# Will this change to a Trainium2 kernel pass its check?

The kernel runs 3 model parts in a row (ditl, mixerb, mamba370) on the 8 cores of one Trainium2 chip. It is written with Tile and Bass and kept as a source tree under src/, which a build step joins into one file. The check builds it, runs it in the instruction-level simulator with the race detector on, and compares the outputs with a reference. The source before the change passes.

## The change

~~~diff
--- a/src/common/memory_map.py
+++ b/src/common/memory_map.py
@@ -124,14 +124,17 @@
 _put("rst2", [128, 32], F32, "msum", "msum")
 _put("tmp2", [128, 8, 32], F32, "msum", "msum")
 _put("y2", [128, 8, 32], BF16, "msum", "end")
-_put("y2_rows", [128, 2, 1024], BF16, "end", "end", at=BUFFERS["w_o"][0])
+for _n in ("00", "01", "10", "11"):
+    _put("y2_rows" + _n, [128, 512], BF16, "end", "end", at=BUFFERS["w_o"][0] if _n == "00" else None)
 _put("mod_all_a", [128, 8, 16], F32, "boot", "end", at=166_400)
 _put("mod_all_b", [128, 8, 32], F32, "boot", "end")
 for _h in "ba":
     _put("mix_all_" + _h, [128, 8, 32], BF16, "boot", "end")
     _put("h2_all_" + _h, [128, 8, 8, 32], BF16, "boot", "end")
     _put("part_all_" + _h, [128, 8, 8, 32], BF16, "boot", "end")
-    _put("y0_all_" + _h, [128, 8, 8, 32], BF16, "boot", "end")
+_put("y0_all_a", [128, 8, 8, 32], BF16, "boot", "end")
+_put("y0_all_b", [128, 8, 6, 32], BF16, "boot", "end")
+_put("y0_rest_b", [128, 8, 2, 32], BF16, "boot", "end")
 _put("stat_all", [1, 2, 8, 32], F32, "boot", "end")
 _put("rms_all", [1, 1, 8, 32], F32, "boot", "end")
 _put("partm_all", [128, 8, 6, 32], BF16, "boot", "end")
--- a/src/common/mlp.py
+++ b/src/common/mlp.py
@@ -18,26 +18,26 @@
         last = max(m for m in range(len(made)) if banks[m] // 2 == pair)
         sec.free(made[last], prog.banks.pair(pair))
     return made
-def down_parts(prog, sec, w, hid, part, made, banks, whole=None, free=()):
+def down_parts(prog, sec, w, hid, part, made, groups, whole=None, free=()):
     nc, pe, act, dve = prog.nc, prog.pe, prog.act, prog.dve
-    tiles, last = part.shape[2], hid.shape[1] - 1
+    last = hid.shape[1] - 1
     for m in range(last + 1):
         pe.after(made[m] if made else None)
-        for i in range(tiles // 2):
+        for i, (bank, tiles) in enumerate(groups):
             if m == 0 and i < len(free):
                 pe.after(free[i])
-            out = prog.banks.f32(banks[i])
-            for ft in (2 * i, 2 * i + 1):
-                inst = nc.tensor.matmul(out[:, ft % 2 * N : (ft % 2 + 1) * N], w[:, m, ft * 128 : (ft + 1) * 128], hid[:, m, :],
-                                        start=m == 0 and ft % 2 == 0, stop=m == last, skip_group_check=True)
+            out = prog.banks.f32(bank)
+            for k, ft in enumerate(tiles):
+                inst = nc.tensor.matmul(out[:, k * N : (k + 1) * N], w[:, m, ft * 128 : (ft + 1) * 128], hid[:, m, :],
+                                        start=m == 0 and k == 0, stop=m == last, skip_group_check=True)
             if m < last:
                 continue
             ready = pe.up(inst)
-            src = out[:, 0 : 2 * N].rearrange("p (f r t) -> p f r t", f=2, r=8)
-            dst = part[:, :, 2 * i : 2 * i + 2, :].rearrange("p r f t -> p f r t")
+            src = out[:, 0 : len(tiles) * N].rearrange("p (f r t) -> p f r t", f=len(tiles), r=8)
+            dst = part[:, :, tiles[0] : tiles[-1] + 1, :].rearrange("p r f t -> p f r t")
             lane = (dve, act)[i % 2]
             lane.after(ready)
             lane.up(nc.vector.tensor_copy(dst, src) if lane is dve else nc.scalar.copy(dst, src))
-            sec.hold(lane, prog.banks.pair(banks[i] // 2), whole or part)
+            sec.hold(lane, prog.banks.pair(bank // 2), whole or part)
     sec.hold(pe, w, hid)
 
--- a/src/common/names.py
+++ b/src/common/names.py
@@ -3,7 +3,7 @@
     "mix_b": "mix_all_b", "mix_a": "mix_all_a",
     "h2_b": "h2_all_b", "h2_a": "h2_all_a",
     "part_b": "part_all_b", "part_a": "part_all_a",
-    "y0_b": "y0_all_b", "y0_a": "y0_all_a",
+    "y0_b": "y0_all_b", "y0_rest": "y0_rest_b", "y0_a": "y0_all_a",
     "stat0": "stat_all", "partm0": "partm_all", "x2": "x2_all",
     "stat1": "stat_all", "partm1": "partm_all", "y1": "y1_all",
     "rms": "rms_all", "partu": "partu_all", "y2": "h2_all_a",
--- a/src/common/store.py
+++ b/src/common/store.py
@@ -1,21 +1,29 @@
-def turn_tile(prog, bank, every, j, tiles):
-    for ft in range(tiles):
+def turn_tile(prog, bank, parts, j):
+    for i, (every, ft) in enumerate((p, ft) for p in parts for ft in range(p.shape[2])):
         for q in range(4):
-            inst = prog.nc.tensor.transpose(bank[32 * q : 32 * q + 32, ft * 128 : (ft + 1) * 128], every[:, 4 * j + q, ft, :], prog.sb("ident")[:])
+            inst = prog.nc.tensor.transpose(bank[32 * q : 32 * q + 32, i * 128 : (i + 1) * 128], every[:, 4 * j + q, ft, :], prog.sb("ident")[:])
     return inst
-def turn_rows(prog, sec, every, tiles, rows, banks, lanes):
+def turn_rows(prog, sec, parts, rows, banks, lanes):
     nc, pe = prog.nc, prog.pe
-    copied = []
+    width = rows.shape[2]
     for j in range(2):
         bank = prog.banks.b16(banks[j])
-        m = pe.up(turn_tile(prog, bank, every, j, tiles))
-        lane, src = lanes[j], bank[:, 0 : tiles * 128]
+        m = pe.up(turn_tile(prog, bank, parts, j))
+        lane, src = lanes[j], bank[:, 0:width]
         lane.after(m)
         m = lane.up(nc.vector.tensor_copy(rows[:, j, :], src) if lane is prog.dve else nc.scalar.copy(rows[:, j, :], src))
         sec.free(m, rows, prog.banks.pair(banks[j] // 2))
-        copied.append(m)
-    sec.hold(pe, every, prog.sb("ident"))
-    return copied
+    sec.hold(pe, prog.sb("ident"), *parts)
+def turn_columns(prog, sec, every, j, half, rows, bank, lane):
+    nc, pe, out = prog.nc, prog.pe, prog.banks.b16(bank)
+    for ft in range(4):
+        for q in range(4):
+            inst = nc.tensor.transpose(out[32 * q : 32 * q + 32, ft * 128 : (ft + 1) * 128], every[:, 4 * j + q, 4 * half + ft, :], prog.sb("ident")[:])
+    m = pe.up(inst)
+    sec.free(m, every, prog.sb("ident"))
+    lane.after(m)
+    m = lane.up(nc.vector.tensor_copy(rows[:], out[:, 0:512]) if lane is prog.dve else nc.scalar.copy(rows[:], out[:, 0:512]))
+    sec.free(m, rows, prog.banks.pair(bank // 2))
 def rows_out(prog, out, first, rows):
     dst = out[first : first + 256, :].rearrange("(j p) f -> p j f", p=128)
     prog.nc.sync.dma_start(out=dst, in_=rows[:])
--- a/src/ditl/attention.py
+++ b/src/ditl/attention.py
@@ -1,4 +1,3 @@
-from src.common import warm
 from src.common.softmax import exponentials, row_max
 from src.ditl import mix, mod, own, qkv
 UNITS = [(qt, head) for qt in (2, 3, 0, 1) for head in (0, 1)]
@@ -11,7 +10,7 @@
     st, ident = sb("stat2"), sb("ident")
     exp, turned, copied, valued = {}, {}, {}, {}
     with prog.section("attention") as sec:
-        sec.hold(pe, sb("qT"), sb("kT"), sb("val"), ident, sb("zeros"))
+        sec.hold(pe, sb("qT"), sb("kT"), sb("val"), ident)
         sec.hold(dve, st)
         mixed = mix.Mixer(prog, sec, UNITS)
         for u in range(DEPTH):
@@ -46,7 +45,6 @@
     rows = slice(64 * head, 64 * head + 64)
     scores, neg_max = prog.banks.f32(S_BANKS[u % 3]), st[:, NEG_MAX + u : NEG_MAX + u + 1]
     pe.after(exp.get(u - 3))
-    warm.fill(prog, scores, 1 if u < DEPTH else 2)
     m = pe.up(nc.tensor.matmul(scores, sb("qT")[rows, qt * 128 : (qt + 1) * 128], sb("kT")[rows, :], start=True, stop=True))
     m = row_max(prog, scores, neg_max, m)
     act.after(turned.get(u - 4))
--- a/src/ditl/ffn.py
+++ b/src/ditl/ffn.py
@@ -4,13 +4,13 @@
 from src.common.elementwise import along
 from src.ditl.config import B_UP, FT, OWN
 ALU = mybir.AluOpType
-UP_BANKS, DOWN_BANKS = (0, 1, 2, 3), (4, 5, 6, 7)
+UP_BANKS, DOWN = (0, 1, 2, 3), ((4, (0, 1)), (5, (2, 3)), (6, (4, 5)), (7, (6, 7)))
 def up(prog, half):
     sb, h2, hid = prog.sb, prog.sb("h2_all_" + half), prog.sb("hid_" + half)
     with prog.section("ffn_up_" + half) as sec:
         tables.load(prog, "gelu")
         if half == "b":
-            warm.keep(prog, sec, DOWN_BANKS[0], 10)
+            warm.keep(prog, sec, DOWN[0][0], 10)
         up_gelu(prog, sec, sb("w_up"), [h2[:, :, ft, :] for ft in range(FT)], hid, sb("col_a")[:, B_UP : B_UP + 4], UP_BANKS)
         if half == "a":
             tables.load(prog, "exp")
@@ -20,7 +20,7 @@
     nc, sb, pool = prog.nc, prog.sb, prog.pool
     hid, x1 = sb("hid_" + half), sb("x1_" + half)
     with prog.section("ffn_down_" + half) as sec:
-        down_parts(prog, sec, sb("w_dn"), hid, sb("part_" + half), None, DOWN_BANKS)
+        down_parts(prog, sec, sb("w_dn"), hid, sb("part_" + half), None, DOWN)
         m = pool.up(nc.gpsimd.tensor_tensor(x1[:], x1[:], along(sb("gated")[:, 1, :], OWN), ALU.add))
         sec.free(m, x1, sb("gated"))
 
--- a/src/ditl/output.py
+++ b/src/ditl/output.py
@@ -1,9 +1,9 @@
 from src.common.store import rows_out, turn_rows
-from src.ditl.config import FT
 BANKS = (6, 7)
 def store(prog, half):
     rows = prog.sb("y0_rows_" + half)
     with prog.section("y0_rows_" + half) as sec:
-        turn_rows(prog, sec, prog.sb("y0_all_" + half), FT, rows, BANKS, (prog.act, prog.dve))
+        parts = [prog.sb(n) for n in (("y0_all_b", "y0_rest_b") if half == "b" else ("y0_all_a",))]
+        turn_rows(prog, sec, parts, rows, BANKS, (prog.act, prog.dve))
     rows_out(prog, prog.outs[0], 256 if half == "b" else 0, rows)
 
--- a/src/mamba370/config.py
+++ b/src/mamba370/config.py
@@ -13,7 +13,7 @@
 U_BANKS = (3, 4, 5, 6)
 GATE_BANK = 7
 CONV_BANKS = (0, 1, 4, 5)
-RUN_BANK, DECAY_BANKS, LINK_BANK, TURN_BANK, MIX_BANKS = 1, (2, 3), 6, 4, (0, 1)
-OUT_BANKS, SS_BANK, SUM_BANK = (2, 3, 5, 7), 6, 2
+RUN_BANK, DECAY_BANKS, LINK_BANK, TURN_BANK, MIX_BANKS = 6, (2, 3), 6, 4, (0, 1)
+OUT, SS_BANK, SUM_BANK = ((2, (0, 1)), (3, (2, 3)), (5, (4, 5)), (7, (6, 7))), 6, 2
 WARM_BANK = 4
 
--- a/src/mamba370/decay.py
+++ b/src/mamba370/decay.py
@@ -1,34 +1,31 @@
 from concourse import mybir
 from src.mamba370.config import A_LOG, DECAY_BANKS, DT_BANK, DT_BIAS, HEADS, RUN_BANK
 ALU, ACTF = mybir.AluOpType, mybir.ActivationFunctionType
-def dt(prog, sec, ready):
+def exponent(prog, sec, *ready):
     nc, sb, act, dve = prog.nc, prog.sb, prog.act, prog.dve
-    pre, low, dts, a, parts, rate = (sb(n) for n in ("dt_pre", "dt_low", "dt", "a", "a_parts", "rate"))
-    src, heads = prog.banks.f32(DT_BANK), sb("heads")
-    rated = act.up(nc.scalar.activation(rate[:], heads[:, A_LOG : A_LOG + HEADS], ACTF.Exp))
+    pre, low, src, heads = sb("dt_pre"), sb("dt_low"), prog.banks.f32(DT_BANK), sb("heads")
+    act.up(nc.scalar.activation(sb("rate")[:], heads[:, A_LOG : A_LOG + HEADS], ACTF.Exp))
     dve.after(*ready)
     for j in range(2):
         m = dve.up(nc.vector.scalar_tensor_tensor(pre[:, j, :], src[:, j * HEADS : (j + 1) * HEADS], sb("tok")[:, j : j + 1],
                                                   heads[:, DT_BIAS : DT_BIAS + HEADS], ALU.mult, ALU.add))
-    read = m
     dve.after(m)
-    m = dve.up(nc.vector.tensor_scalar(low[:], pre[:], -1.0, None, ALU.mult))
-    dve.after(m)
+    dve.after(dve.up(nc.vector.tensor_scalar(low[:], pre[:], -1.0, None, ALU.mult)))
     m = dve.up(nc.vector.tensor_tensor(low[:], low[:], pre[:], ALU.min))
     act.after(m)
     act.after(act.up(nc.scalar.activation(low[:], low[:], ACTF.Exp)))
-    m = act.up(nc.scalar.activation(low[:], low[:], ACTF.Ln, bias=1.0))
-    dve.after(m)
-    m_dt = dve.up(nc.vector.scalar_tensor_tensor(dts[:], pre[:], 0.0, low[:], ALU.max, ALU.add))
-    dve.after(m_dt, rated)
-    m = dve.up(nc.vector.scalar_tensor_tensor(a[:], dts[:], -1.0, rate[:].unsqueeze(1).to_broadcast([128, 2, HEADS]), ALU.mult, ALU.mult))
-    dve.after(m)
-    m = dve.up(nc.vector.tensor_copy(parts[:, 0], a[:]))
-    dve.after(m)
-    m = dve.up(nc.vector.tensor_tensor(parts[:, 1], a[:], parts[:, 0], ALU.subtract))
     sec.hold(act, heads)
     sec.hold(dve, heads)
-    return m_dt, m, read
+    return act.up(nc.scalar.activation(low[:], low[:], ACTF.Ln, bias=1.0))
+def dt(prog, softplus):
+    nc, sb, dve = prog.nc, prog.sb, prog.dve
+    dts, a, parts = sb("dt"), sb("a"), sb("a_parts")
+    dve.after(softplus)
+    m_dt = dve.up(nc.vector.scalar_tensor_tensor(dts[:], sb("dt_pre")[:], 0.0, sb("dt_low")[:], ALU.max, ALU.add))
+    dve.after(m_dt)
+    dve.after(dve.up(nc.vector.scalar_tensor_tensor(a[:], dts[:], -1.0, sb("rate")[:].unsqueeze(1).to_broadcast([128, 2, HEADS]), ALU.mult, ALU.mult)))
+    dve.after(dve.up(nc.vector.tensor_copy(parts[:, 0], a[:])))
+    return m_dt, dve.up(nc.vector.tensor_tensor(parts[:, 1], a[:], parts[:, 0], ALU.subtract))
 def runs(prog, sec, ready, bank_free):
     nc, sb, pe, dve = prog.nc, prog.sb, prog.pe, prog.dve
     parts, step, out = sb("a_parts"), sb("steps"), prog.banks.f32(RUN_BANK)
--- a/src/mamba370/layer.py
+++ b/src/mamba370/layer.py
@@ -8,18 +8,22 @@
         warm.keep(prog, sec, GATE_BANK, 20)
         m_rst, m_tok = norm.roots(prog, sec)
         m_dt = proj.dt(prog, sec)
-        u = {tile: proj.u_tile(prog, tile) for tile in (GET, PUT, VAL, VAL + 1)}
+        u = {GET: proj.u_tile(prog, GET), PUT: proj.u_tile(prog, PUT)}
+        softplus = decay.exponent(prog, sec, m_dt, m_tok)
+        tables.load(prog, "silu")
+        ub = {GET: proj.scale_u(prog, GET, u[GET], m_rst), PUT: proj.scale_u(prog, PUT, u[PUT])}
+        silu = {}
+        for tile, other in ((GET, VAL), (PUT, VAL + 1)):
+            u[other] = proj.u_tile(prog, other)
+            silu[tile] = conv.silu(prog, tile, conv.convolve(prog, tile, (ub[tile], m_rst)))
         gates = proj.gates(prog)
-        m_dt, m_parts, dt_read = decay.dt(prog, sec, (m_dt, m_tok))
-        tables.load(prog, "silu")
-        ub = {GET: proj.scale_u(prog, GET, u[GET], m_rst)}
-        m_neg = decay.runs(prog, sec, m_parts, m_tok)
-        ub |= {tile: proj.scale_u(prog, tile, u[tile]) for tile in (PUT, VAL, VAL + 1)}
+        m_dt, m_parts = decay.dt(prog, softplus)
+        ub |= {tile: proj.scale_u(prog, tile, u[tile]) for tile in (VAL, VAL + 1)}
+        for tile in (VAL, VAL + 1):
+            silu[tile] = conv.silu(prog, tile, conv.convolve(prog, tile, (ub[tile],)))
+        m_neg = decay.runs(prog, sec, m_parts, ub[VAL + 1])
         gu = proj.scale_gates(prog, gates)
-        free = {GET: m_rst, PUT: m_neg, VAL: ub[PUT], VAL + 1: ub[VAL]}
-        silu = {}
-        for tile in (GET, PUT, VAL, VAL + 1):
-            silu[tile] = conv.silu(prog, tile, conv.convolve(prog, tile, (ub[tile], free[tile])))
+        dt_read = softplus
         spread = [decay.spread(prog, sec, 0, dt_read), decay.spread(prog, sec, 1, ub[GET])]
         linked = mixing.link(prog, sec, silu[GET], silu[PUT], ub[VAL + 1])
         m_vdt = mixing.values(prog, sec, m_dt, silu[VAL], silu[VAL + 1])
--- a/src/mamba370/out.py
+++ b/src/mamba370/out.py
@@ -4,13 +4,13 @@
 from src.common.mlp import down_parts
 from src.common.norms import inverse_root
 from src.common.partials import add_up
-from src.mamba370.config import EPS, FT, OUT_BANKS, OWN, SS_BANK, SUM_BANK, T, WARM_BANK
+from src.mamba370.config import EPS, FT, OUT, OWN, SS_BANK, SUM_BANK, T, WARM_BANK
 ALU = mybir.AluOpType
 CHANNELS = 2048
 def parts(prog, sec, gated, squares):
     nc, sb, pe, act = prog.nc, prog.sb, prog.pe, prog.act
     part, ss = sb("partu"), prog.banks.f32(SS_BANK)[:, 0:T]
-    down_parts(prog, sec, sb("w_om"), sb("m2g"), part[:, :, 0:FT, :], gated, OUT_BANKS, part)
+    down_parts(prog, sec, sb("w_om"), sb("m2g"), part[:, :, 0:FT, :], gated, OUT, part)
     pe.after(squares[-1])
     for i in range(2):
         inst = nc.tensor.matmul(ss, sb("ones")[:], sb("sqm")[:, i, :], start=i == 0, stop=i == 1)
--- a/src/mamba370/output.py
+++ b/src/mamba370/output.py
@@ -1,9 +1,12 @@
-from src.common.store import rows_out, turn_rows
-from src.mamba370.config import FT
-BANKS = (0, 7)
+from src.common.store import turn_columns
+BANKS = ((0, 3), (5, 7))
 def store(prog):
-    rows = prog.sb("y2_rows")
-    with prog.section("y2_rows") as sec:
-        turn_rows(prog, sec, prog.sb("h2_all_a"), FT, rows, BANKS, (prog.act, prog.dve))
-    rows_out(prog, prog.outs[2], 0, rows)
+    every = prog.sb("h2_all_a")
+    for j in range(2):
+        for half in range(2):
+            rows = prog.sb(f"y2_rows{j}{half}")
+            with prog.section(f"y2_rows{j}{half}") as sec:
+                turn_columns(prog, sec, every, j, half, rows, BANKS[j][half], (prog.dve, prog.act)[half])
+            queue = (prog.nc.sync, prog.nc.scalar)[half]
+            queue.dma_start(out=prog.outs[2][j * 128 : (j + 1) * 128, half * 512 : (half + 1) * 512], in_=rows[:])
 
--- a/src/mixerb/channel_mix.py
+++ b/src/mixerb/channel_mix.py
@@ -1,12 +1,12 @@
 from src.common import tables
 from src.common.mlp import down_parts, up_gelu
-from src.mixerb.config import B_UP, DOWN_BANKS, FT, UP_BANKS
+from src.mixerb.config import B_UP, DOWN, FT, UP_BANKS
 def run(prog, sec, block, ready, copied):
     sb = prog.sb
     hc, hid = sb("hc"), sb("hidm")
     bias = sb("col_b")[:, B_UP[block] : B_UP[block] + 3]
     made = up_gelu(prog, sec, sb(f"cu{block}"), [hc[:, ft, :] for ft in range(FT)], hid, bias, UP_BANKS, ready, (None, None, copied[0]))
-    down_parts(prog, sec, sb(f"cd{block}"), hid, sb(f"partm{block}"), made, DOWN_BANKS, free=(copied[0], copied[1]))
+    down_parts(prog, sec, sb(f"cd{block}"), hid, sb(f"partm{block}"), made, DOWN, free=(copied[0], copied[1], None, made[0]))
     tables.load(prog, "exp")
     sec.hold(prog.pe, hc)
     sec.hold(prog.act, sb("col_b"), hid)
--- a/src/mixerb/config.py
+++ b/src/mixerb/config.py
@@ -11,5 +11,6 @@
 ENTER_BANKS = (0, 3)
 WARM_ROWS = 0
 WARM_BANK = 4
-UP_BANKS, DOWN_BANKS, SUM_BANK = (4, 5, 6), (7, 0, 1), 2
+UP_BANKS, SUM_BANK = (4, 5, 6), 2
+DOWN = ((7, (0, 1)), (0, (2, 3)), (1, (4,)), (4, (5,)))
 
--- a/src/mixerb/output.py
+++ b/src/mixerb/output.py
@@ -1,8 +1,8 @@
 from src.common.store import rows_out, turn_rows
-from src.mixerb.config import FT, ROW_BANKS
+from src.mixerb.config import ROW_BANKS
 def store(prog):
     rows = prog.sb("y1_rows")
     with prog.section("y1_rows") as sec:
-        turn_rows(prog, sec, prog.sb("y1_all"), FT, rows, ROW_BANKS, (prog.act, prog.dve))
+        turn_rows(prog, sec, [prog.sb("y1_all")], rows, ROW_BANKS, (prog.act, prog.dve))
     rows_out(prog, prog.outs[1], 0, rows)
 
--- a/src/mixerb/rows.py
+++ b/src/mixerb/rows.py
@@ -9,11 +9,11 @@
     nc, sb, pe, act, dve = prog.nc, prog.sb, prog.pe, prog.act, prog.dve
     st, h, xn, gain = sb("row_stats"), sb("ht"), sb("xn"), sb(f"g_t{block}")
     tables.load(prog, "gelu")
-    warm.keep(prog, sec, WARM_ROWS, 16 if block else 6)
+    if block:
+        warm.keep(prog, sec, WARM_ROWS, 16)
     counted = columns(prog, sec)
     x = [prog.banks.b16(b)[:, 0:D] for b in ROW_BANKS]
-    turned = [pe.up(turn_tile(prog, prog.banks.b16(ROW_BANKS[j]), every, j, FT)) for j in range(2)]
-    warm.keep(prog, sec, WARM_ROWS, 5)
+    turned = [pe.up(turn_tile(prog, prog.banks.b16(ROW_BANKS[j]), [every], j)) for j in range(2)]
     dve.after(counted)
     shifted = dve.up(nc.vector.scalar_tensor_tensor(st[:, SHIFT : SHIFT + 2], st[:, MEAN : MEAN + 2], -1.0, st[:, RSTD : RSTD + 2], ALU.mult, ALU.mult))
     dve.after(turned[0])
--- a/src/mixerb/token_mix.py
+++ b/src/mixerb/token_mix.py
@@ -13,17 +13,16 @@
         for n in range(2):
             b = B_T[block] + n * HALF
             nc.tensor.matmul(banks.wide(m, HALF)[:, n, :], w1[:, block, m * 128 : (m + 1) * 128], line[0:1, b : b + HALF], start=True, stop=False)
-    for j in range(2):
-        pe.after(ready[j])
-        for m in range(3):
+    for m in range(3):
+        for j in range(2):
+            pe.after(ready[j] if m == 0 else None)
             for n in range(2):
                 inst = nc.tensor.matmul(banks.wide(m, HALF)[:, n, :], tu[:, j, m * 128 : (m + 1) * 128], h[:, j, n * HALF : (n + 1) * HALF],
                                         start=False, stop=j == 1)
-            if j:
-                act.after(pe.up(inst))
-                b = B_TU[block] + m
-                made.append(act.up(nc.scalar.activation(u[:, m, :].rearrange("p (n f) -> p n f", n=2), banks.wide(m, HALF), ACTF.Gelu_apprx_tanh,
-                                                        bias=sb("col_b")[:, b : b + 1])))
+        act.after(pe.up(inst))
+        b = B_TU[block] + m
+        made.append(act.up(nc.scalar.activation(u[:, m, :].rearrange("p (n f) -> p n f", n=2), banks.wide(m, HALF), ACTF.Gelu_apprx_tanh,
+                                                bias=sb("col_b")[:, b : b + 1])))
     tables.load(prog, "exp")
     sec.hold(act, sb("col_b"), u)
     parts = [(j, n, banks.wide(X1_PAIRS[j], HALF)[:, n, :]) for j in range(2) for n in range(2)]
--- a/src/schedule.py
+++ b/src/schedule.py
@@ -56,23 +56,24 @@
     for half in "ba":
         proj.project(prog, half)
         exchange.gather("h2_" + half, sb("h2_" + half))
-    prog.stream.run("loads_block0", mixerb_loads.block(prog, 0), after=sb("h2_all_a"))
+    consts.columns(prog, "b", 7)
     ffn.up(prog, "b")
     ffn.down(prog, "b")
     exchange.scatter("part_b", sb("part_b"))
+    prog.stream.run("loads_block0", mixerb_loads.block(prog, 0), after=sb("part_all_b"))
     ffn.up(prog, "a")
     finish.finish(prog, "b")
-    exchange.gather("y0_b", sb("y0_b"))
+    exchange.gather("y0_b", sb("y0_b")[:, 0:6, :])
     enter.stats(prog, 0, sb("y0_b"))
     exchange.gather_rows("stat0", sb("stat_row"))
+    token_mix.sums_of_up(prog, 0)
     ffn.down(prog, "a")
     exchange.let_pass("y0_all_b")
+    exchange.gather("y0_rest", sb("y0_b")[:, 6:8, :])
     exchange.scatter("part_a", sb("part_a"))
 def mixer(prog):
     sb, exchange = prog.sb, prog.exchange
     load_later(prog)
-    consts.columns(prog, "b", 7)
-    token_mix.sums_of_up(prog, 0)
     block.run(prog, 0, sb("y0_all_b"))
     exchange.scatter("partm0", sb("partm0"))
     finish.finish(prog, "a")
~~~

## Review

The change touches PSUM banks. The hazards are bank 6 shared by runs and link, bank 1 for conv, and bank 4 in the mixer down. What waits does layer.py form around link?

~~~text
$ cat -n src/mamba370/layer.py | sed -n '1,49p'
1	from src.common import tables, warm
2	from src.mamba370 import conv, decay, mixing, norm, out, proj
3	from src.mamba370.config import GATE_BANK, GET, G_O, HEADS, PUT, VAL
4	def run(prog):
5	    sb = prog.sb
6	    act, dve = prog.act, prog.dve
7	    with prog.section("mamba") as sec:
8	        warm.keep(prog, sec, GATE_BANK, 20)
9	        m_rst, m_tok = norm.roots(prog, sec)
10	        m_dt = proj.dt(prog, sec)
11	        u = {tile: proj.u_tile(prog, tile) for tile in (GET, PUT, VAL, VAL + 1)}
12	        gates = proj.gates(prog)
13	        m_dt, m_parts, dt_read = decay.dt(prog, sec, (m_dt, m_tok))
14	        tables.load(prog, "silu")
15	        ub = {GET: proj.scale_u(prog, GET, u[GET], m_rst)}
16	        m_neg = decay.runs(prog, sec, m_parts, m_tok)
17	        ub |= {tile: proj.scale_u(prog, tile, u[tile]) for tile in (PUT, VAL, VAL + 1)}
18	        gu = proj.scale_gates(prog, gates)
19	        free = {GET: m_rst, PUT: m_neg, VAL: ub[PUT], VAL + 1: ub[VAL]}
20	        silu = {}
21	        for tile in (GET, PUT, VAL, VAL + 1):
22	            silu[tile] = conv.silu(prog, tile, conv.convolve(prog, tile, (ub[tile], free[tile])))
23	        spread = [decay.spread(prog, sec, 0, dt_read), decay.spread(prog, sec, 1, ub[GET])]
24	        linked = mixing.link(prog, sec, silu[GET], silu[PUT], ub[VAL + 1])
25	        m_vdt = mixing.values(prog, sec, m_dt, silu[VAL], silu[VAL + 1])
26	        mixing.skips(prog)
27	        m_sg = conv.silu_gates(prog, gu)
28	        tables.load(prog, "exp")
29	        fades = [decay.fade(prog, h, spread[h], m_neg) for h in (0, 1)]
30	        for h in (2, 3):
31	            spread.append(decay.spread(prog, sec, h, fades[h - 2]))
32	            fades.append(decay.fade(prog, h, spread[h]))
33	        lf = [mixing.weights(prog, h, fades[h], linked) for h in range(HEADS)]
34	        prog.pe.after(gu)
35	        warm.keep(prog, sec, GATE_BANK, 4)
36	        gated, squares = [], []
37	        for i in range(2):
38	            m = mixing.heads(prog, i, lf[2 * i + 1], m_vdt)
39	            g, s = mixing.gate(prog, i, sb("col_b")[:, G_O + i : G_O + i + 1], m, m_sg)
40	            gated.append(g)
41	            squares.append(s)
42	        out.parts(prog, sec, gated, squares)
43	        tables.load(prog, "exp")
44	        work = [sb(n) for n in ("rst", "tok", "ub", "gu", "uc", "sg", "dt_pre", "dt_low", "dt", "a", "a_parts", "rate", "neg_run",
45	                                "fade", "link", "lf", "vdt", "m2", "m2g", "sqm", "diag", "col_b", "ident")]
46	        for lane in prog.lanes:
47	            sec.hold(lane, *work)
48	        for lane in (act, dve):
49	            sec.hold(lane, *prog.banks.pairs)
~~~

Layer.py line 24 gives link the marks silu[GET], silu[PUT] and ub[VAL + 1], and no mark of runs. With RUN_BANK at 6 like LINK_BANK, the end of runs decides. Which engine writes and which reads RUN_BANK in decay.py, and what mark comes back?

~~~text
$ cat -n src/mamba370/decay.py | sed -n '1,65p'
1	from concourse import mybir
2	from src.mamba370.config import A_LOG, DECAY_BANKS, DT_BANK, DT_BIAS, HEADS, RUN_BANK
3	ALU, ACTF = mybir.AluOpType, mybir.ActivationFunctionType
4	def dt(prog, sec, ready):
5	    nc, sb, act, dve = prog.nc, prog.sb, prog.act, prog.dve
6	    pre, low, dts, a, parts, rate = (sb(n) for n in ("dt_pre", "dt_low", "dt", "a", "a_parts", "rate"))
7	    src, heads = prog.banks.f32(DT_BANK), sb("heads")
8	    rated = act.up(nc.scalar.activation(rate[:], heads[:, A_LOG : A_LOG + HEADS], ACTF.Exp))
9	    dve.after(*ready)
10	    for j in range(2):
11	        m = dve.up(nc.vector.scalar_tensor_tensor(pre[:, j, :], src[:, j * HEADS : (j + 1) * HEADS], sb("tok")[:, j : j + 1],
12	                                                  heads[:, DT_BIAS : DT_BIAS + HEADS], ALU.mult, ALU.add))
13	    read = m
14	    dve.after(m)
15	    m = dve.up(nc.vector.tensor_scalar(low[:], pre[:], -1.0, None, ALU.mult))
16	    dve.after(m)
17	    m = dve.up(nc.vector.tensor_tensor(low[:], low[:], pre[:], ALU.min))
18	    act.after(m)
19	    act.after(act.up(nc.scalar.activation(low[:], low[:], ACTF.Exp)))
20	    m = act.up(nc.scalar.activation(low[:], low[:], ACTF.Ln, bias=1.0))
21	    dve.after(m)
22	    m_dt = dve.up(nc.vector.scalar_tensor_tensor(dts[:], pre[:], 0.0, low[:], ALU.max, ALU.add))
23	    dve.after(m_dt, rated)
24	    m = dve.up(nc.vector.scalar_tensor_tensor(a[:], dts[:], -1.0, rate[:].unsqueeze(1).to_broadcast([128, 2, HEADS]), ALU.mult, ALU.mult))
25	    dve.after(m)
26	    m = dve.up(nc.vector.tensor_copy(parts[:, 0], a[:]))
27	    dve.after(m)
28	    m = dve.up(nc.vector.tensor_tensor(parts[:, 1], a[:], parts[:, 0], ALU.subtract))
29	    sec.hold(act, heads)
30	    sec.hold(dve, heads)
31	    return m_dt, m, read
32	def runs(prog, sec, ready, bank_free):
33	    nc, sb, pe, dve = prog.nc, prog.sb, prog.pe, prog.dve
34	    parts, step, out = sb("a_parts"), sb("steps"), prog.banks.f32(RUN_BANK)
35	    tri, ones = step[:, 0:128], step[:, 128:256]
36	    pe.after(ready, bank_free)
37	    for j, terms in enumerate((((tri, 0),), ((ones, 0), (tri, 1)))):
38	        n = 0
39	        for mat, tile in terms:
40	            for p in range(2):
41	                inst = nc.tensor.matmul(out[:, j * HEADS : (j + 1) * HEADS], mat, parts[:, p, tile, :], start=n == 0, stop=n == 2 * len(terms) - 1)
42	                n += 1
43	    m = pe.up(inst)
44	    sec.hold(pe, parts, step)
45	    dve.after(m)
46	    return dve.up(nc.vector.tensor_scalar(sb("neg_run")[:].rearrange("p j h -> p (j h)"), out[:, 0 : 2 * HEADS], -1.0, None, ALU.mult))
47	def spread(prog, sec, head, bank_free):
48	    nc, sb, pe = prog.nc, prog.sb, prog.pe
49	    parts, step, out = sb("a_parts"), sb("steps"), prog.banks.f32(DECAY_BANKS[head % 2])
50	    tri2 = step[:, 0:128].unsqueeze(1).to_broadcast([128, 2, 128])
51	    pe.after(bank_free)
52	    nc.tensor.matmul(out[:, 0:384], sb("ident")[:], sb("mask3")[:], start=True, stop=False)
53	    for p in range(2):
54	        nc.tensor.matmul(out[:, 0:384], parts[:, p, 0, head : head + 1].to_broadcast([128, 128]), step[:], start=False, stop=False)
55	        inst = nc.tensor.matmul(out[:, 128:384].rearrange("p (b t) -> p b t", b=2), parts[:, p, 1, head : head + 1].to_broadcast([128, 128]), tri2,
56	                                start=False, stop=p == 1)
57	    sec.hold(pe, sb("mask3"), sb("ident"))
58	    return pe.up(inst)
59	def fade(prog, head, *ready):
60	    nc, sb, act = prog.nc, prog.sb, prog.act
61	    src, out, neg = prog.banks.f32(DECAY_BANKS[head % 2]), sb("fade"), sb("neg_run")
62	    act.after(*ready)
63	    for j, cols in enumerate((slice(0, 256), slice(256, 384))):
64	        m = act.up(nc.scalar.activation(out[:, head, cols], src[:, cols], ACTF.Exp, bias=neg[:, j, head : head + 1]))
65	    return m
~~~

Decay.py lines 41 to 46 show PE writing columns 0 to 8 of RUN_BANK and DVE reading them, with the DVE mark returned; the two spreads ahead of link (layer.py line 23) are not given m_neg. Does link in mixing.py write columns of LINK_BANK that overlap, and on which marks?

~~~text
$ cat -n src/mamba370/mixing.py | sed -n '1,52p'
1	from concourse import mybir
2	from src.common.elementwise import along
3	from src.mamba370.config import GET, HEADS, LINK_BANK, MIX_BANKS, PUT, T, TURN_BANK, VAL
4	ALU, ACTF = mybir.AluOpType, mybir.ActivationFunctionType
5	def link(prog, sec, *ready):
6	    nc, sb, pe, dve = prog.nc, prog.sb, prog.pe, prog.dve
7	    uc, out = sb("uc"), prog.banks.f32(LINK_BANK)
8	    pe.after(*ready)
9	    nc.tensor.matmul(out[:, 0:T], uc[:, PUT, 0:128], uc[:, GET, :], start=True, stop=True)
10	    m = pe.up(nc.tensor.matmul(out[:, T : T + 128], uc[:, PUT, 128:256], uc[:, GET, 128:256], start=True, stop=True))
11	    dve.after(m)
12	    return dve.up(nc.vector.tensor_copy(sb("link")[:], out[:, 0:384]))
13	def values(prog, sec, m_dt, *ready):
14	    nc, sb, pe, dve = prog.nc, prog.sb, prog.pe, prog.dve
15	    uc, bank = sb("uc"), prog.banks.b16(TURN_BANK)
16	    pe.after(*ready)
17	    for j in range(2):
18	        for i in range(2):
19	            inst = nc.tensor.transpose(bank[:, j * 256 + i * 128 : j * 256 + (i + 1) * 128], uc[:, VAL + i, j * 128 : (j + 1) * 128], sb("ident")[:])
20	    m = pe.up(inst)
21	    dve.after(m, m_dt)
22	    for j in range(2):
23	        src = bank[:, j * 256 : (j + 1) * 256].rearrange("p (h e) -> p h e", h=HEADS)
24	        dst = sb("vdt")[:, j, :].rearrange("p (h e) -> p h e", h=HEADS)
25	        m = dve.up(nc.vector.tensor_tensor(dst, src, along(sb("dt")[:, j, :], 64), ALU.mult))
26	    return m
27	def weights(prog, head, *ready):
28	    nc, sb, dve = prog.nc, prog.sb, prog.dve
29	    dve.after(*ready)
30	    return dve.up(nc.vector.tensor_tensor(sb("lf")[:, head, :], sb("fade")[:, head, :], sb("link")[:], ALU.mult))
31	def skips(prog):
32	    nc, sb = prog.nc, prog.sb
33	    for i in range(2):
34	        nc.tensor.matmul(prog.banks.f32(MIX_BANKS[i])[:, 0:T], sb("diag")[:, 16 + i, :], sb("uc")[:, VAL + i, :], start=True, stop=True)
35	def heads(prog, i, *ready):
36	    nc, sb, pe = prog.nc, prog.sb, prog.pe
37	    out, vdt, lf = prog.banks.f32(MIX_BANKS[i]), sb("vdt"), sb("lf")
38	    pe.after(*ready)
39	    for h in (2 * i, 2 * i + 1):
40	        rows = slice(64 * (h % 2), 64 * (h % 2) + 64)
41	        nc.tensor.matmul(out[rows, 0:T], vdt[:, 0, h * 64 : (h + 1) * 64], lf[:, h, 0:T], start=False, stop=False, skip_group_check=True)
42	        inst = nc.tensor.matmul(out[rows, 128:T], vdt[:, 1, h * 64 : (h + 1) * 64], lf[:, h, T:384], start=False, stop=True, skip_group_check=True)
43	    return pe.up(inst)
44	def gate(prog, i, g_o, *ready):
45	    nc, sb, act, dve = prog.nc, prog.sb, prog.act, prog.dve
46	    m2 = sb("m2")
47	    dve.after(*ready)
48	    m = dve.up(nc.vector.tensor_tensor(m2[:, i, :], prog.banks.f32(MIX_BANKS[i])[:, 0:T], sb("sg")[:, i, :], ALU.mult))
49	    act.after(m)
50	    squared = act.up(nc.scalar.activation(sb("sqm")[:, i, :], m2[:, i, :], ACTF.Square))
51	    dve.after(m)
52	    return dve.up(nc.vector.tensor_scalar(sb("m2g")[:, i, :], m2[:, i, :], g_o, None, ALU.mult)), squared
~~~

Mixing.py lines 7 to 10 show link writing columns 0 to 384 of LINK_BANK on PE after its three marks, so the columns overlap with runs. Do u_tile, scale_u and scale_gates in proj.py put any PE wait on a later DVE count between runs and link?

~~~text
$ cat -n src/mamba370/proj.py | sed -n '1,35p'
1	from concourse import mybir
2	from src.common.elementwise import across
3	from src.mamba370.config import DT_BANK, GATE_BANK, HEADS, KT, T, U_BANKS, W_DT, W_GATE, W_U
4	ALU = mybir.AluOpType
5	def dt(prog, sec):
6	    nc, sb, pe = prog.nc, prog.sb, prog.pe
7	    y, w, out = sb("y1_all"), sb("w_in"), prog.banks.f32(DT_BANK)
8	    for j in range(2):
9	        for q in range(4):
10	            for ft in range(KT):
11	                inst = nc.tensor.matmul(out[32 * q : 32 * q + 32, j * HEADS : (j + 1) * HEADS], y[:, 4 * j + q, ft, :], w[:, ft, W_DT : W_DT + HEADS],
12	                                        start=ft == 0, stop=ft == KT - 1)
13	    sec.hold(pe, y, w)
14	    return pe.up(inst)
15	def channels(prog, out, first):
16	    nc, pe, y, w = prog.nc, prog.pe, prog.sb("y1_all"), prog.sb("w_in")
17	    for ft in range(KT):
18	        inst = nc.tensor.matmul(out, w[:, ft, first : first + 128], y[:, :, ft, :], start=ft == 0, stop=ft == KT - 1)
19	    return pe.up(inst)
20	def u_tile(prog, tile):
21	    return channels(prog, prog.banks.f32(U_BANKS[tile])[:, 0:T], W_U[tile])
22	def gates(prog):
23	    out = prog.banks.f32(GATE_BANK)
24	    for i in range(2):
25	        m = channels(prog, out[:, i * T : (i + 1) * T], W_GATE + 128 * i)
26	    return m
27	def scale_u(prog, tile, *ready):
28	    nc, sb, dve = prog.nc, prog.sb, prog.dve
29	    dve.after(*ready)
30	    return dve.up(nc.vector.tensor_tensor(sb("ub")[:, tile, 3 : 3 + T], prog.banks.f32(U_BANKS[tile])[:, 0:T], sb("rst")[:], ALU.mult))
31	def scale_gates(prog, *ready):
32	    nc, sb, dve = prog.nc, prog.sb, prog.dve
33	    dve.after(*ready)
34	    src = prog.banks.f32(GATE_BANK)[:, 0 : 2 * T].rearrange("p (i t) -> p i t", i=2)
35	    return dve.up(nc.vector.tensor_tensor(sb("gu")[:], src, across(sb("rst")[:], 2), ALU.mult))
~~~

The conv functions supply the silu marks that link receives. Which engine does conv.py use for convolve and silu, and could a silu mark that link waits for follow the DVE read of runs?

~~~text
$ cat -n src/mamba370/conv.py | sed -n '1,18p'
1	from concourse import mybir
2	from src.mamba370.config import CONV_BANKS, T
3	ACTF = mybir.ActivationFunctionType
4	def convolve(prog, tile, ready):
5	    nc, sb, pe = prog.nc, prog.sb, prog.pe
6	    out = prog.banks.f32(CONV_BANKS[tile])[:, 0:T]
7	    pe.after(*ready)
8	    for tap in range(4):
9	        inst = nc.tensor.matmul(out, sb("diag")[:, 4 * tile + tap, :], sb("ub")[:, tile, tap : tap + T], start=tap == 0, stop=tap == 3)
10	    return pe.up(inst)
11	def silu(prog, tile, ready):
12	    nc, sb, act = prog.nc, prog.sb, prog.act
13	    act.after(ready)
14	    return act.up(nc.scalar.activation(sb("uc")[:, tile, :], prog.banks.f32(CONV_BANKS[tile])[:, 0:T], ACTF.Silu))
15	def silu_gates(prog, ready):
16	    nc, sb, act = prog.nc, prog.sb, prog.act
17	    act.after(ready)
18	    return act.up(nc.scalar.activation(sb("sg")[:].rearrange("p i t -> p (i t)"), sb("gu")[:].rearrange("p i t -> p (i t)"), ACTF.Silu))
~~~

As the changed layer.py calls them, proj.py and conv.py put no PE wait on the mark of runs, so the PE write in link and the DVE read in runs stay unordered by these lines. Which files in docs/ describe the race detector?

~~~text
$ grep -rnE '[Rr]ace detect|race_detect|happens.before|[Rr]aces? |RaceDet' docs
(library or docs, not printed)
~~~

The docs lines that the grep returned mostly match the word trace; docs/SKILL.md line 168 names critical sections in 02-tile.md. Which lines of lib/concourse describe the detector's ordering and PSUM?

~~~text
$ grep -rnE 'race.?detector.*(PSUM|order|clock|semaphore)|vector.?clock|happens.?before|class .*Race' lib/concourse
(library or docs, not printed)
~~~

~~~text
$ grep -rnE 'tile_critical|keepalive_nop' docs/trainium-docs/programming-models/02-tile.md
(library or docs, not printed)
~~~

The grep on lib/concourse pointed to race_detector.pyi lines 41 to 112, with data, semaphore and PsumBankConflict classes, and the grep on 02-tile.md to its lines 118 to 140 on critical sections. What does race_detector.pyi say raises PsumBankConflict, and how are accesses ordered?

~~~text
$ cat -n lib/concourse/race_detector.pyi | sed -n '36,112p'
(library or docs, not printed)
~~~

The grep on 02-tile.md also pointed to its line 170. What waits does Tile add between the body instructions of a section?

~~~text
$ cat -n docs/trainium-docs/programming-models/02-tile.md | sed -n '116,175p'
(library or docs, not printed)
~~~

Accesses of two engines that share a bank of PSUM and a quadrant of 32 partitions raise PsumBankConflict if nothing orders them, even where their bytes differ, and 02-tile.md says Tile adds no waits between body instructions. Norm.roots runs ahead of the convolutions, whose PUT tile in bank 1 now waits for m_rst. Which banks and marks does norm.roots use?

~~~text
$ cat -n src/mamba370/norm.py | sed -n '1,36p'
1	from concourse import mybir
2	from src.common.own_norm import rms_stats
3	from src.mamba370.config import ENTER_BANK, EPS, FT, G_A, SOURCE, T
4	ALU = mybir.AluOpType
5	SPREAD_BANK, TOK_BANK = 0, 1
6	def stats(prog):
7	    sb, y1, row = prog.sb, prog.sb("y1"), prog.sb("rms_row")
8	    with prog.section("mamba_enter") as sec:
9	        m = rms_stats(prog, sec, y1[:], row[:], SOURCE, EPS, ENTER_BANK)
10	        sec.free(m, row)
11	        sec.free((prog.dve, prog.dve.n), y1)
12	def fold_gain(prog):
13	    nc, dve, w, col = prog.nc, prog.dve, prog.sb("w_in"), prog.sb("col_b")
14	    gain = lambda f: col[:, G_A + f : G_A + f + 1]
15	    with prog.section("mamba_gain") as sec:
16	        last = [dve.up(nc.vector.tensor_scalar(w[:, f, :], w[:, f, :], gain(f), None, ALU.mult)) for f in (6, 7)][-1]
17	        for f in range(FT - 2):
18	            if f < 2:
19	                dve.after(last)
20	                m = dve.up(nc.vector.scalar_tensor_tensor(w[:, f, :], w[:, f, :], gain(f), w[:, f + 6, :], ALU.mult, ALU.add))
21	            else:
22	                m = dve.up(nc.vector.tensor_scalar(w[:, f, :], w[:, f, :], gain(f), None, ALU.mult))
23	        sec.free(m, w, col)
24	def roots(prog, sec):
25	    nc, sb, pe, dve = prog.nc, prog.sb, prog.pe, prog.dve
26	    row, rst, tok = sb("rms_all")[:].rearrange("p w r t -> p (w r t)"), sb("rst"), sb("tok")
27	    tall = prog.banks.f32(TOK_BANK)
28	    for j in range(2):
29	        inst = nc.tensor.matmul(tall[:, j : j + 1], row[:, j * 128 : (j + 1) * 128], sb("one")[:], start=True, stop=True)
30	    m_tok = pe.up(inst)
31	    m = pe.up(nc.tensor.matmul(prog.banks.f32(SPREAD_BANK)[:, 0:T], sb("one_row")[:], row, start=True, stop=True))
32	    sec.hold(pe, sb("rms_all"), sb("one"), sb("one_row"))
33	    dve.after(m_tok)
34	    m_tok = dve.up(nc.vector.tensor_copy(tok[:], tall[:, 0:2]))
35	    dve.after(m)
36	    return dve.up(nc.vector.tensor_copy(rst[:], prog.banks.f32(SPREAD_BANK)[:, 0:T])), m_tok
~~~

The mixer down groups now use bank 4, also an up bank and WARM_BANK; which marks does up_gelu in mlp.py return and wait for on these banks?

~~~text
$ cat -n src/common/mlp.py | sed -n '1,42p'
1	from concourse import mybir
2	ACTF = mybir.ActivationFunctionType
3	N = 256
4	def up_gelu(prog, sec, w, tiles, hid, bias, banks, ready=None, free=()):
5	    nc, pe, act = prog.nc, prog.pe, prog.act
6	    made = []
7	    for m in range(hid.shape[1]):
8	        out = prog.banks.f32(banks[m])[:, 0:N]
9	        pe.after(free[m] if m < len(free) else None)
10	        for k, tile in enumerate(tiles):
11	            if ready and m == 0:
12	                pe.after(ready[k])
13	            inst = nc.tensor.matmul(out, w[:, k, m * 128 : (m + 1) * 128], tile, start=k == 0, stop=k == len(tiles) - 1)
14	        act.after(pe.up(inst))
15	        made.append(act.up(nc.scalar.activation(hid[:, m, :], out, ACTF.Gelu_apprx_tanh, bias=bias[:, m : m + 1])))
16	    sec.hold(pe, w)
17	    for i, pair in enumerate(sorted({b // 2 for b in banks})):
18	        last = max(m for m in range(len(made)) if banks[m] // 2 == pair)
19	        sec.free(made[last], prog.banks.pair(pair))
20	    return made
21	def down_parts(prog, sec, w, hid, part, made, banks, whole=None, free=()):
22	    nc, pe, act, dve = prog.nc, prog.pe, prog.act, prog.dve
23	    tiles, last = part.shape[2], hid.shape[1] - 1
24	    for m in range(last + 1):
25	        pe.after(made[m] if made else None)
26	        for i in range(tiles // 2):
27	            if m == 0 and i < len(free):
28	                pe.after(free[i])
29	            out = prog.banks.f32(banks[i])
30	            for ft in (2 * i, 2 * i + 1):
31	                inst = nc.tensor.matmul(out[:, ft % 2 * N : (ft % 2 + 1) * N], w[:, m, ft * 128 : (ft + 1) * 128], hid[:, m, :],
32	                                        start=m == 0 and ft % 2 == 0, stop=m == last, skip_group_check=True)
33	            if m < last:
34	                continue
35	            ready = pe.up(inst)
36	            src = out[:, 0 : 2 * N].rearrange("p (f r t) -> p f r t", f=2, r=8)
37	            dst = part[:, :, 2 * i : 2 * i + 2, :].rearrange("p r f t -> p f r t")
38	            lane = (dve, act)[i % 2]
39	            lane.after(ready)
40	            lane.up(nc.vector.tensor_copy(dst, src) if lane is dve else nc.scalar.copy(dst, src))
41	            sec.hold(lane, prog.banks.pair(banks[i] // 2), whole or part)
42	    sec.hold(pe, w, hid)
~~~

The lines read on decay.py, mixing.py, layer.py, proj.py and conv.py leave bank 6 unordered between runs and link. Does the check report that pair?

## Verdict

1. The change moves RUN_BANK from 1 to 6, the bank of LINK_BANK and of U_BANKS[VAL + 1], and calls runs after the four convolutions.
2. Before, runs used bank 1. Its later PE writer, convolve of PUT, waited for m_neg, the DVE read. Link in bank 6 needed ub[VAL + 1].
3. Now runs waits for ub[VAL + 1], which covers the older reader of bank 6. PE writes columns 0 to 8 there (decay.py 41); DVE reads them (46).
4. PE then waits for softplus and ub[GET] in spread, and for silu[GET], silu[PUT] and ub[VAL + 1] in link. These marks precede the DVE read; none is m_neg. Link writes columns 0 to 384 of bank 6 (mixing.py 9-10).
5. 02-tile.md says Tile adds no waits between the instructions of a section body; race_detector.pyi has PsumBankConflict for unordered accesses of two engines that share both a bank and a quadrant of 32 partitions. The pair should fire.
6. Closed: conv PUT in bank 1, since ub[PUT] follows the DVE copy of TOK_BANK (norm.py 34); mixer down bank 4 by made[0].
7. Open: the queue order of the moved loads and y0_rest, and the sections of the last store. None of the lines read shows a failure there, so the bank 6 race weighs most.

Forecast: data race.

## The check

~~~text
tile_stack_ditl_mixerb_mamba370.py: 56 modules, 1771 lines
E   concourse.bass_interp.WorkerRaceCondition: Worker process crashed during simulation: 1 (exit code 1), 2 (exit code 1), 3 (exit code 1), 4 (exit code 1), 5 (exit code 1), 6 (exit code 1), 7 (exit code 1), 8 (exit code 1)
E   Worker 1 raised bass_rust.PsumBankConflict: PSUM bank conflict (core 0): PE WRITE(pair3) and the earlier DVE READ(pair3) both use PSUM bank 6, partitions 0-31, and nothing orders them: the earlier instruction is DVE instruction #158 and engine PE is only synchronized with DVE instructions through #157. Two engines may not access one 2048-byte PSUM bank within the same 32-partition quadrant at the same time, reads included and whether or not their bytes overlap (here partitions 0-127 on DVE and 0-127 on PE): the bank is one single-ported RAM per partition and the hardware does not arbitrate. On trn2 the NEFF runs to completion and NRT reports TRAINIUM_NC_ERROR_TYPE_PSUM_COLLISION (NRT_EXEC_COMPLETED_WITH_ERR, code 1004), a colliding read can return corrupted data and a colliding Activation or DVE write is mostly dropped; measured for every pairing of a PE write, an Activation read or write and a DVE read or write in one block, clean across quadrants and across banks. Order the two with a semaphore wait, or put them on different banks. (neuron-cc's scheduler fences such pairs, in a
E   Prior Instruction I-2623 : DVE TensorScalarPtr wait:S[lane_pe]>=140 out=[dt.float32@timed_kernel/neg_run_211_set:[[8, 128], [1, 8]]] in=[dt.float32@pair3_set:[[1024, 128], [1, 8]], -1] op0=AluOpType.mult reverse0=False op1=AluOpType.bypass reverse1=False apply_transpose=False is_tensor_scalar_addr=False is_scalar_tensor_tensor=False is_tensor_tensor_scan=False negate_second_output=False  update:S[lane_dve]++1 layer=timed_kernel
E   Current Instruction I-2641 :  PE Matmult wait:S[lane_dve]>=157 out=[dt.float32@pair3_set:[[1024, 128], [1, 256]]] in=[dt.bfloat16@timed_kernel/uc_202_set:[[1024, 128], [1, 256]], dt.bfloat16@timed_kernel/uc_202_set+256:[[1024, 128], [1, 128]]] start_tensor_calc=True stop_tensor_calc=True tile_size=(128, 128) tile_position=(0, 0)  layer=timed_kernel
E   Prior READ AP: PhysicalAccessPattern(ap=[[1024, 128], [1, 8]], offset=0, dtype=dt.float32, dynamic_ap_info=None, memref='pair3', memsetref='pair3_set', shape_register=None, bass_ap=None)
E   Current WRITE AP: PhysicalAccessPattern(ap=[[1024, 128], [1, 256]], offset=0, dtype=dt.float32, dynamic_ap_info=None, memref='pair3', memsetref='pair3_set', shape_register=None, bass_ap=None)
E   Prior Instruction Traceback:
E     File "test_sim_stack_ditl_mixerb_mamba370.py", line 1161, in test_tile_stack_ditl_mixerb_mamba370
E       _rtest()
E     File "test_sim_stack_ditl_mixerb_mamba370.py", line 867, in test_tile_stack_ditl_mixerb_mamba370
E       _ret = tile_stack_ditl_mixerb_mamba370_kernel(tc, ins, outs)
E     File "src/main.py:8, in tile_stack_ditl_mixerb_mamba370_kernel
E       schedule__run(tc, ins, outs)
E     File "src/schedule.py:28, in schedule__run
E       schedule__mamba(prog)
E     File "src/schedule.py:98, in schedule__mamba
E       mamba370_layer__run(prog)
E     File "src/mamba370/layer.py:24, in mamba370_layer__run
E       m_neg = mamba370_decay__runs(prog, sec, m_parts, ub[mamba370_config__VAL + 1])
E     File "src/mamba370/decay.py:43, in mamba370_decay__runs
E       return dve.up(nc.vector.tensor_scalar(sb("neg_run")[:].rearrange("p j h -> p (j h)"), out[:, 0 : 2 * mamba370_config__HEADS], -1.0, None, mamba370_decay__ALU.mult))
E   Current Instruction Traceback:
E     File "test_sim_stack_ditl_mixerb_mamba370.py", line 1161, in test_tile_stack_ditl_mixerb_mamba370
E       _rtest()
E     File "test_sim_stack_ditl_mixerb_mamba370.py", line 867, in test_tile_stack_ditl_mixerb_mamba370
E       _ret = tile_stack_ditl_mixerb_mamba370_kernel(tc, ins, outs)
E     File "src/main.py:8, in tile_stack_ditl_mixerb_mamba370_kernel
E       schedule__run(tc, ins, outs)
E     File "src/schedule.py:28, in schedule__run
E       schedule__mamba(prog)
E     File "src/schedule.py:98, in schedule__mamba
E       mamba370_layer__run(prog)
E     File "src/mamba370/layer.py:28, in mamba370_layer__run
E       linked = mamba370_mixing__link(prog, sec, silu[mamba370_config__GET], silu[mamba370_config__PUT], ub[mamba370_config__VAL + 1])
E     File "src/mamba370/mixing.py:9, in mamba370_mixing__link
E       nc.tensor.matmul(out[:, 0:mamba370_config__T], uc[:, mamba370_config__PUT, 0:128], uc[:, mamba370_config__GET, :], start=True, stop=True)
E   (The other workers' errors are in this exception's `raised`, and on stderr.)
1 failed
~~~

## Finding the cause

The result confirms the pair: DVE instruction 158 reads bank 6 in runs and PE in link waits for 157. Where do link, runs, m_neg, RUN_BANK and LINK_BANK occur in src/mamba370 after the change, for the exact lines to patch?

~~~text
$ grep -rnE 'mixing\.link|decay\.runs|m_neg|RUN_BANK|LINK_BANK' src/mamba370
src/mamba370/mixing.py:3:from src.mamba370.config import GET, HEADS, LINK_BANK, MIX_BANKS, PUT, T, TURN_BANK, VAL
src/mamba370/mixing.py:7:    uc, out = sb("uc"), prog.banks.f32(LINK_BANK)
src/mamba370/config.py:16:RUN_BANK, DECAY_BANKS, LINK_BANK, TURN_BANK, MIX_BANKS = 6, (2, 3), 6, 4, (0, 1)
src/mamba370/layer.py:24:        m_neg = decay.runs(prog, sec, m_parts, ub[VAL + 1])
src/mamba370/layer.py:28:        linked = mixing.link(prog, sec, silu[GET], silu[PUT], ub[VAL + 1])
src/mamba370/layer.py:33:        fades = [decay.fade(prog, h, spread[h], m_neg) for h in (0, 1)]
src/mamba370/decay.py:2:from src.mamba370.config import A_LOG, DECAY_BANKS, DT_BANK, DT_BIAS, HEADS, RUN_BANK
src/mamba370/decay.py:31:    parts, step, out = sb("a_parts"), sb("steps"), prog.banks.f32(RUN_BANK)
~~~

The grep shows link in layer.py line 28 with ub[VAL + 1] as its last mark, while line 24 yields m_neg and runs shares bank 6 with link. Does passing m_neg to link, in place of ub[VAL + 1], let the check pass?

The message names PE writing pair3, bank 6, at layer.py line 28 (link, mixing.py line 9) while DVE instruction 158 reads bank 6 in runs (layer.py line 24, decay.py line 43), with PE synchronized only through DVE 157. The change sets RUN_BANK to 6 in config.py line 16, where LINK_BANK is also 6. The order on PE is: runs waits for ub[VAL + 1], writes bank 6; spread follows; link waits for silu[GET], silu[PUT] and ub[VAL + 1] again, and writes bank 6. The DVE negation that returns m_neg comes after ub[VAL + 1] on DVE, so that mark does not cover it. Before the change runs used bank 1, and ub[VAL + 1] was the right mark for bank 6.

~~~diff
--- a/src/mamba370/layer.py
+++ b/src/mamba370/layer.py
@@ -25,7 +25,7 @@
         gu = proj.scale_gates(prog, gates)
         dt_read = softplus
         spread = [decay.spread(prog, sec, 0, dt_read), decay.spread(prog, sec, 1, ub[GET])]
-        linked = mixing.link(prog, sec, silu[GET], silu[PUT], ub[VAL + 1])
+        linked = mixing.link(prog, sec, silu[GET], silu[PUT], m_neg)
         m_vdt = mixing.values(prog, sec, m_dt, silu[VAL], silu[VAL + 1])
         mixing.skips(prog)
         m_sg = conv.silu_gates(prog, gu)
~~~

With m_neg as its mark, link on PE waits for DVE instruction 158, which follows ub[VAL + 1] on DVE, so both earlier readers of bank 6 are covered. The conflict should go away, and the check likely passes, since no DVE step before m_neg waits for link; the last store after it was not closed by lines read.

~~~text
tile_stack_ditl_mixerb_mamba370.py: 56 modules, 1771 lines
Relative error of output 0 in the simulator: 2.312e-03
Relative error of output 1 in the simulator: 5.176e-03
Relative error of output 2 in the simulator: 6.714e-03
1 passed
~~~

## Why

The change sets RUN_BANK in src/mamba370/config.py to 6, the value LINK_BANK already has, and in src/mamba370/layer.py calls runs after ub[VAL + 1] is made, while link keeps its marks. On PE, link then writes bank 6 after waiting for DVE count 157, but the DVE read in runs that yields m_neg is instruction 158. The check stopped with PsumBankConflict on pair3, bank 6, naming these two accesses. With m_neg in place of ub[VAL + 1] in link, and no other edit, the check passed.

Here link held, before the change and after the patch, where its DVE mark was that of the last DVE read of bank 6 issued ahead of it in the section, and failed where that mark was one DVE instruction short of that read.

Read before the verdict: src/mamba370/layer.py:1-49, src/mamba370/decay.py:1-65, src/mamba370/mixing.py:1-52, src/mamba370/proj.py:1-35, src/mamba370/conv.py:1-18, lib/concourse/race_detector.pyi:36-112, docs/trainium-docs/programming-models/02-tile.md:116-175, src/mamba370/norm.py:1-36, src/common/mlp.py:1-42.
